# Will this change to a Trainium2 kernel pass its check?

The kernel runs 4 model parts in a row (eva02, gmlpl, whispd, pythia410) on the 8 cores of one Trainium2 chip. It is written with Tile and Bass and kept as a source tree under src/, which a build step joins into one file. The check builds it, runs it in the instruction-level simulator with the race detector on, and compares the outputs with a reference. The source before the change passes.

## The change

~~~diff
--- a/src/common/constants.py
+++ b/src/common/constants.py
@@ -10,9 +10,9 @@
         self.power = zone.take("power", [128, 1], F32)
         self.ones = zone.take("ones_row", [1, 128], BF16)
         self.prime = zone.take("prime", [1, 1], F32)
-        self.many = zone.take("ones_rows", [32, 128], BF16)
-        self.even = zone.take("even", [32, 16], BF16)
-        self.odd = zone.take("odd", [1, 16], BF16)
+        self.many = zone.take("ones_rows", [48, 128], BF16)
+        self.even = zone.take("even", [48, 16], BF16)
+        self.odd = zone.take("odd", [48, 16], BF16)
         nc.gpsimd.memset(self.ident32[:], 1.0)
         nc.gpsimd.affine_select(out=self.ident32[:], in_=self.ident32[:], pattern=[[-1, 128]], compare_op=Alu.is_equal, fill=0.0, base=0, channel_multiplier=1)
         nc.vector.tensor_copy(self.ident[:], self.ident32[:])
--- a/src/common/own.py
+++ b/src/common/own.py
@@ -18,7 +18,7 @@
 def add_rows(env, s, k, ps, land, n, a, picks=None):
     for b in range(n):
         for h in range(2):
-            mm = env.nc.tensor.matmul(ps[h], lhsT=picks[:, b, :] if picks else pick(k, n, b, a), rhs=land[:, b, ps.cols(h)], start=False, stop=b == n - 1)
+            mm = env.nc.tensor.matmul(ps[h], lhsT=picks[:, b, :] if picks is not None else pick(k, n, b, a), rhs=land[:, b, ps.cols(h)], start=False, stop=b == n - 1)
     return [s.pe(mm)] * 2
 def sum_rows(env, s, k, ps, land, n, a, seeds):
     seed_rows(env, s, ps, seeds)
--- a/src/eva02/ffn.py
+++ b/src/eva02/ffn.py
@@ -1,8 +1,6 @@
 from concourse.mybir import AluOpType as Alu
 from concourse.mybir import ActivationFunctionType as Act
-from src.common import shared_stats
 from src.common.section import wait
-from src.common.warm import BANK, prime
 from src.eva02 import config as c
 class Gate:
     def __init__(self, env, s, p, k, w, pair_of, free=None):
@@ -50,29 +48,6 @@
         return self.statistics(i, self.product(i, silu))
     def activate(self, i):
         return self.multiply(i, self.silu(i))
-class LastSlot:
-    def __init__(self, env, p, k, w, pair):
-        self.env, self.p, self.k, self.w, self.pair, self.i = env, p, k, w, pair, w.n - 1
-    def start(self, s):
-        self.gate = Gate(self.env, s, self.p, self.k, self.w, {self.i: self.pair})
-        self.gate.biases()
-        for kt in range(c.KT):
-            self.gate.block(kt)
-        prime(self.env, s, self.k, Act.Silu)
-        s.keep([self.gate.done[self.i], self.gate.silu(self.i)], self.env.arena.pairs[self.pair])
-    def multiply(self, s):
-        self.gate.s = s
-        self.made = self.gate.multiply(self.i, None)
-        return self.made
-    def turn_out(self, s):
-        t = s.used[BANK] = shared_stats.turn_out(self.env, s, self.k, self.w.hst, self.w.st_rows, BANK, self.made, s.used.get(BANK))
-        s.keep(t, *self.env.arena.homes([BANK]))
-def normalize(env, s, w, mv_ready):
-    wait(env.nc.vector, mv_ready)
-    for i in range(w.n):
-        t = s.dve(env.nc.vector.tensor_scalar(out=w.hid[:, i, :], in0=w.hid[:, i, :], scalar1=w.mv[:, i, 0:1], scalar2=w.mv[:, i, 1:2], op0=Alu.subtract, op1=Alu.mult))
-    s.keep(t, w.mv, w.hid)
-    return t
 def turn_hidden(env, s, p, k, w, i, bank, ready, on_act):
     nc, cols = env.nc, slice(i * 128, (i + 1) * 128)
     ps = env.arena.bank16(bank, c.FFK * 128, c.FFW).rearrange("p (j n) -> p j n", j=c.FFK)
--- a/src/eva02/own.py
+++ b/src/eva02/own.py
@@ -33,27 +33,28 @@
 def low(env, s, w):
     t = s.pool(env.nc.gpsimd.tensor_tensor(out=w.xo[:], in0=w.x1[:], in1=high(w.x1), op=Alu.subtract))
     s.keep(t, w.x1, w.xo)
-def scale(env, s, p, k, w, bank):
-    nc, n = env.nc, w.own
-    mean, r, shift = (w.mv[:, i:i + 1] for i in range(3))
-    t = power(env, s, r, c.EPS, k.power[:n], s.dve(nc.vector.bn_aggr(out=w.mv[:, 0:2], in_=w.st_own[:])))
+def scale(env, s, p, k, w, bank, slots):
+    nc, rows = env.nc, slice(16 * slots.start, 16 * slots.stop)
+    n = rows.stop - rows.start
+    mean, r, shift = (w.mv[rows, i:i + 1] for i in range(3))
+    t = power(env, s, r, c.EPS, k.power[rows], s.dve(nc.vector.bn_aggr(out=w.mv[rows, 0:2], in_=w.st_own[rows])))
     s.keep(t, w.st_own, k.power)
     wait(nc.vector, t)
-    s.dve(nc.vector.tensor_scalar(out=w.diag[:, 0, :], in0=k.ident[:n, :n], scalar1=r, scalar2=None, op0=Alu.mult))
+    s.dve(nc.vector.tensor_scalar(out=w.diag[rows, 0, :n], in0=k.ident[rows, rows], scalar1=r, scalar2=None, op0=Alu.mult))
     wait(nc.vector, s.dve(nc.vector.tensor_scalar(out=shift, in0=mean, scalar1=r, scalar2=-1.0, op0=Alu.mult, op1=Alu.mult)))
-    t = s.dve(nc.vector.tensor_scalar(out=w.diag[:, 1, :], in0=k.ident[:n, :n], scalar1=shift, scalar2=None, op0=Alu.mult))
+    t = s.dve(nc.vector.tensor_scalar(out=w.diag[rows, 1, :n], in0=k.ident[rows, rows], scalar1=shift, scalar2=None, op0=Alu.mult))
     s.keep(t, w.mv)
-    rows, lin = env.arena.bank(bank, n), env.arena.bank(bank, 64 + n, 16)[:, 64:]
+    spread, lin = env.arena.bank(bank, n), env.arena.bank(bank, 64 + n, 16)[:, 64:]
     wait(nc.tensor, t, s.used.get(bank))
-    nc.tensor.matmul(rows, lhsT=k.many[:n, :], rhs=w.diag[:, 0, :], start=True, stop=True)
-    nc.tensor.matmul(lin, lhsT=k.even[:n, :], rhs=w.diag[:, 1, :], start=True, stop=False)
-    t = s.pe(nc.tensor.matmul(lin, lhsT=k.odd[:], rhs=k.ones[:, :n], start=False, stop=True))
-    s.keep(t, w.diag, k.many, k.even, k.odd, k.ones)
+    nc.tensor.matmul(spread, lhsT=k.many[rows, :], rhs=w.diag[rows, 0, :n], start=True, stop=True)
+    nc.tensor.matmul(lin, lhsT=k.even[rows, :], rhs=w.diag[rows, 1, :n], start=True, stop=False)
+    t = s.pe(nc.tensor.matmul(lin, lhsT=k.odd[rows, :], rhs=k.ident[rows, rows], start=False, stop=True))
+    s.keep(t, w.diag, k.many, k.even, k.odd, k.ident)
     wait(nc.vector, t)
-    for b in range(w.n):
-        s.dve(nc.vector.tensor_tensor(out=w.pick[:, b, :], in0=pick(k, w.n, b), in1=rows, op=Alu.mult))
-    t = s.used[bank] = s.dve(nc.vector.tensor_copy(w.lin[:], lin))
-    s.keep(t, w.pick, w.lin, k.picks[16][0], *env.arena.homes([bank]))
+    for i, b in enumerate(slots):
+        s.dve(nc.vector.tensor_tensor(out=w.pick[:, b, :n], in0=pick(k, len(slots), i), in1=spread, op=Alu.mult))
+    t = s.used[bank] = s.dve(nc.vector.tensor_copy(w.lin[:, rows], lin))
+    s.keep(t, w.pick, w.lin, k.ident, k.picks[16][0], *env.arena.homes([bank]))
 def gain_and_bias(env, s, p, k, banks, free):
     nc, a = env.nc, env.arena
     wait(nc.vector, free)
@@ -72,17 +73,15 @@
     s.keep(u, p.gbrow)
 def seed_ffn(env, s, p, k, w, pair, whole):
     eye = k.ident[:32, :32]
-    seeds = [(k.ones[:, :32], p.brow[1])]
+    seeds = [(k.ones[:, :32], p.brow[1]), (w.lin[:, :32], p.gb)] + [(eye, high(w.x1)), (eye, w.xo)] * whole
+    t = seed_rows(env, s, Halves(env.arena, pair, 32, 512), seeds)
+    s.keep(t, p.brow[1], w.lin, p.gb, k.ones, env.arena.pairs[pair])
     if whole:
-        seeds += [(eye, high(w.x1)), (eye, w.xo), (w.lin[:], p.gb)]
-    t = seed_rows(env, s, Halves(env.arena, pair, 32, 512), seeds)
-    s.keep(t, p.brow[1], k.ones, env.arena.pairs[pair])
-    if whole:
-        s.keep(t, w.x1, w.xo, w.lin, p.gb, k.ident)
+        s.keep(t, w.x1, w.xo, k.ident)
 def sum_ffn(env, s, k, w, pair):
-    ps, picks = Halves(env.arena, pair, 32, 512), getattr(w, "pick", None)
-    ticks = add_rows(env, s, k, ps, w.land, 2, 16, picks)
-    s.keep(ticks[-1], w.land, picks or k.picks[16][0])
+    ps = Halves(env.arena, pair, 32, 512)
+    ticks = add_rows(env, s, k, ps, w.land, 2, 16, w.pick)
+    s.keep(ticks[-1], w.land, w.pick)
     return ps, ticks
 def add_residual(env, s, w, ps, ticks, rows=slice(0, 32)):
     for h in range(2):
@@ -92,9 +91,9 @@
     return t
 def rest(env, s, p, k, w, pair):
     ps = Halves(env.arena, pair, 16, 512)
-    seed_rows(env, s, ps, [(k.ones[:, :16], p.brow[1])])
-    ticks = add_rows(env, s, k, ps, w.land[:, 2:3, :], 1, 16)
-    s.keep(ticks[-1], w.land, k.picks[16][0], p.brow[1], k.ones)
+    seed_rows(env, s, ps, [(k.ones[:, :16], p.brow[1]), (w.lin[:, 32:48], p.gb)])
+    ticks = add_rows(env, s, k, ps, w.land[:, 2:3, :], 1, 16, w.pick[:, 2:3, :16])
+    s.keep(ticks[-1], w.land, w.pick, w.lin, p.gb, p.brow[1], k.ones)
     add_residual(env, s, w, ps, ticks, slice(32, 48))
 def copy_out(env, s, w, ps, ready, pair):
     for h in range(2):
--- a/src/eva02/pieces.py
+++ b/src/eva02/pieces.py
@@ -1,28 +1,56 @@
+from concourse.mybir import AluOpType as Alu
 from concourse.mybir import ActivationFunctionType as Act
 from src.common.section import wait
 from src.eva02 import config as c
 class Pieces:
     def __init__(self, env, p, k, w):
-        self.env, self.nc, self.p, self.k, self.w = env, env.nc, p, k, w
+        self.env, self.nc, self.p, self.k, self.w, self.last = env, env.nc, p, k, w, w.n - 1
     def down(self, fill):
         for j in range(c.FFK):
-            fill.add(lambda s, bank, j=j: self.turn_hidden(s, bank, j))
-        for i in range(self.w.n - 1):
+            fill.add(lambda s, bank, j=j: self.turn_hidden(s, bank, (j,), range(self.last)))
+        for i in range(self.last):
             for h in range(2):
                 fill.add(lambda s, bank, i=i, h=h: self.down_half(s, bank, i, h), needs=i + h == 0)
     def rest(self, fill):
+        for g in range(2):
+            fill.add(lambda s, bank, g=g: self.gate_half(s, bank, g))
+        fill.add(lambda s, bank: self.turn_hidden(s, bank, range(c.FFK), (self.last,)), needs=True)
         for h in range(2):
-            fill.add(lambda s, bank, h=h: self.down_half(s, bank, self.w.n - 1, h))
-    def turn_hidden(self, s, bank, j):
-        nc, p, w = self.nc, self.p, self.w
-        ps = self.env.arena.bank16(bank, w.n * 128, c.FFW)
-        for i in range(w.n):
-            tr = nc.tensor.transpose(ps[:, i * 128:(i + 1) * 128], w.hid[:, i, j * c.FFW:(j + 1) * c.FFW], self.k.ident[:])
+            fill.add(lambda s, bank, h=h: self.down_half(s, bank, self.last, h), needs=h == 0)
+    def gate_half(self, s, bank, g):
+        nc, p, w, i = self.nc, self.p, self.w, self.last
+        ps = self.env.arena.bank(bank, c.FF)
+        nc.tensor.matmul(ps, lhsT=self.k.ones[:], rhs=p.bgu[:, g, :], start=True, stop=False)
+        for kt in range(c.KT):
+            mm = nc.tensor.matmul(ps, lhsT=w.ht[:, kt, i * 128:(i + 1) * 128], rhs=p.wgu[:, kt, g, :], start=False, stop=kt == c.KT - 1)
+        t = s.pe(mm)
+        s.keep(t, w.ht, p.wgu, p.bgu, self.k.ones)
+        yield
+        silu = p.silu[0]
+        if g == 0:
+            wait(nc.scalar, t)
+            u = self.made = s.act(nc.scalar.activation(out=silu[:], in_=ps, func=Act.Silu))
+            self.section = s
+            s.keep(u, silu)
+            return u
+        wait(nc.vector, t, self.made if s is self.section else None)
+        u = s.dve(nc.vector.tensor_tensor(out=w.hid[:, i, :], in0=ps, in1=silu[:], op=Alu.mult))
+        wait(nc.vector, u)
+        v = s.dve(nc.vector.bn_stats(out=w.hst[:, i, :], in_=w.hid[:, i, :]))
+        s.keep(v, w.hid, w.hst, silu)
+        return v
+    def turn_hidden(self, s, bank, blocks, slots):
+        nc, p, w, n = self.nc, self.p, self.w, len(slots) * 128
+        ps = self.env.arena.bank16(bank, len(blocks) * n, c.FFW).rearrange("p (j n) -> p j n", n=n)
+        for at, j in enumerate(blocks):
+            for b, i in enumerate(slots):
+                tr = nc.tensor.transpose(ps[:, at, b * 128:(b + 1) * 128], w.hid[:, i, j * c.FFW:(j + 1) * c.FFW], self.k.ident[:])
         t = s.pe(tr)
+        s.keep(t, w.hid, self.k.ident)
         yield
         wait(nc.scalar, t)
-        u = s.act(nc.scalar.activation(out=w.hidt[:, j, :], in_=ps, func=Act.Identity, scale=p.cols2("g_hid", j), bias=p.cols2("b_hid", j)))
-        s.keep(t, w.hid, self.k.ident)
+        for at, j in enumerate(blocks):
+            u = s.act(nc.scalar.activation(out=w.hidt[:, j, slots[0] * 128:slots[0] * 128 + n], in_=ps[:, at, :], func=Act.Identity, scale=p.cols2("g_hid", j)))
         s.keep(u, w.hidt, p.cols2.cols)
         return u
     def down_half(self, s, bank, i, h):
--- a/src/eva02/plan.py
+++ b/src/eva02/plan.py
@@ -1,7 +1,6 @@
 from src.common.arena import F32
 from src.common.columns import Columns
 from src.common.norm import NormBuffers, STATS
-from src.common.shared_stats import landing
 from src.eva02 import config as c
 class Plan:
     def __init__(self, env, k):
@@ -66,16 +65,11 @@
         self.ln = NormBuffers(zone, f"e_ln2_{w}", own, c.D, k.power)
         self.hid = t(f"e_hid_{w}", [128, n, c.FF])
         self.hst = t(f"e_hst_{w}", [128, n, STATS], F32)
-        if w == "a":
-            self.st_own = t("e_st_own", [own, 8, STATS], F32)
-            self.mv = t("e_mv_a", [own, 3], F32)
-            self.diag = t("e_diag", [own, 2, own])
-            self.pick = t("e_pick", [128, n, own])
-            self.lin = t("e_lin", [16, own])
-        else:
-            self.st_rows = t(f"e_str_{w}", [n * STATS, 128], F32)
-            self.st_all = landing(zone, f"e_sta_{w}", n)
-            self.mv = t(f"e_mv_{w}", [128, n, 2], F32)
+        self.st_own = t(f"e_st_own_{w}", [own, 8, STATS], F32)
+        self.mv = t(f"e_mv_{w}", [own, 3], F32)
+        self.diag = t(f"e_diag_{w}", [own, 2, 32])
+        self.pick = t(f"e_pick_{w}", [128, n, 32])
+        self.lin = t(f"e_lin_{w}", [16, own])
         self.hidt = t(f"e_hidt_{w}", [c.FFW, c.FFK, n * 128])
         self.out = env.arena["link"].take(f"e_out_{w}", [own, c.D])
 
--- a/src/eva02/steps.py
+++ b/src/eva02/steps.py
@@ -1,5 +1,4 @@
 from concourse.mybir import ActivationFunctionType as Act
-from src.common import shared_stats
 from src.common.rows import turn_slots
 from src.common.section import Section, wait
 from src.common.warm import prime, warm
@@ -93,10 +92,6 @@
 def gate(env, k, p, wave, slots, pair_of):
     with Section(env, f"eva_gate_{wave}") as s:
         gate_slots(env, s, k, p, p.w[wave], slots, pair_of)
-def gate_last(env, last):
-    with Section(env, "eva_gate_last") as s:
-        last.start(s)
-        env.rank_on(env.nc.vector)
 def gate_and_down(env, k, p, pair):
     w, wb, pairs = p.w["a"], p.w["b"], env.arena.pairs
     with Section(env, "eva_gate_a") as s:
@@ -117,21 +112,13 @@
             ffn.down_slot(env, s, p, w, i, i, turned[i], hid[i])
         s.keep(own.sum_attention(env, s, k, wb, pair), pairs[pair])
         own.gain_and_bias(env, s, p, k, (6, 7), turned)
-def scale(env, k, p):
-    with Section(env, "eva_scale") as s:
-        env.fill.put(s, 1)
-        own.scale(env, s, p, k, p.w["a"], 6)
+def scale(env, k, p, wave, slots, bank, pieces=0):
+    with Section(env, f"eva_scale_{wave}") as s:
+        env.fill.put(s, pieces)
+        own.scale(env, s, p, k, p.w[wave], bank, slots)
 def seeds(env, k, p, pair):
     with Section(env, "eva_seeds") as s:
         own.seed_ffn(env, s, p, k, p.w["a"], pair, True)
-def collect_hidden(env, k, p, wave):
-    w = p.w[wave]
-    with Section(env, f"eva_norm_{wave}") as s:
-        done, mv = shared_stats.collect(env, s, k, w.st_all, w.mv, w.n, 6, c.EPS)
-        s.keep(done, env.arena.pairs[3])
-        s.keep(mv, w.mv)
-        env.fill.put(s, 1)
-        warm(env, s, k, 2)
 def finish(env, k, p, wave, pair, norm, idle=0):
     w = p.w[wave]
     with Section(env, f"eva_out_{wave}") as s:
--- a/src/gmlpl/steps.py
+++ b/src/gmlpl/steps.py
@@ -5,20 +5,15 @@
 from src.common.warm import prime, warm
 from src.gmlpl import config as c
 from src.gmlpl import output, project, spatial
-def project_in(env, k, p, wave, last):
+def project_in(env, k, p, wave):
     w, pairs = p.w[wave], env.arena.pairs
     with Section(env, f"gmlp_in_{wave}") as s:
         prime(env, s, k, Act.Gelu_apprx_tanh)
         v = project.GateHalf(env, s, p, k, w)
-        env.fill.put(s, 1)
-        used = last.multiply(s)
-        def ahead():
-            v.biases()
-            last.turn_out(s)
-        ready = turn_slots(env, s, k, w.rows, w.ht, (4, 5, 6), p.cols, "g_a", "b_a", (1, 3, 5), v.block, extra=ahead)
+        ready = turn_slots(env, s, k, w.rows, w.ht, (4, 5, 6), p.cols, "g_a", "b_a", (1, 3, 5), v.block, extra=v.biases)
         s.keep(ready, p.cols.cols)
         st = v.activate()
-        spatial.turn_positions(env, s, p, k, (2, 3, 4, 5), [ready, used])
+        spatial.turn_positions(env, s, p, k, (2, 3, 4, 5), ready)
         t = shared_stats.turn_out(env, s, k, w.vst, w.st_rows, 6, st, ready)
         s.keep(t, pairs[3])
 def project_main(env, k, p, wave):
@@ -31,15 +26,12 @@
         done, mv = shared_stats.collect(env, s, k, w.st_all, w.mv, w.n, 6, c.EPS)
         s.keep(done, env.arena.pairs[3])
         spatial.norm_gate(env, s, p, w, mv)
-def mix(env, k, p, between):
+def mix(env, k, p):
     w, pairs = p.w["a"], env.arena.pairs
     with Section(env, "gmlp_mix_a") as s:
         ps_done, mv = shared_stats.collect(env, s, k, w.st_all, w.mv, w.n, 6, c.EPS)
         s.keep(ps_done, pairs[3])
-        done = between(s)
-        warm(env, s, k, 3)
-        wait(env.nc.tensor, done)
-        env.fill.put(s, 3, (7, 3, 2))
+        env.fill.put(s, 5, (7, 3, 2))
         warm(env, s, k, 1)
         normed = spatial.norm_gate(env, s, p, w, mv)
         mixed = spatial.mix(env, s, p, k, w, (4, 5, 6), normed, ps_done)
--- a/src/schedule.py
+++ b/src/schedule.py
@@ -10,7 +10,6 @@
 from src.eva02 import load as eload
 from src.eva02 import steps as eva
 from src.eva02.attention import Pipeline
-from src.eva02.ffn import LastSlot, normalize
 from src.eva02.pieces import Pieces as EvaPieces
 from src.eva02.plan import Plan as EvaPlan
 from src.gmlpl import config as gc
@@ -34,6 +33,7 @@
 ZONES = (("const", 1792), ("front", 43520), ("main", 22528), ("wave_a", 33920), ("wave_b", 44288), ("side", 58496), ("link", 8192))
 ORDERED = {mybir.EngineType.PE, mybir.EngineType.Activation, mybir.EngineType.DVE, mybir.EngineType.Pool}
 TO_DRAM = "R (b a) d -> S b (R a) d"
+STATS_TO_OWNERS = "R (S a) b s -> S (b a) R s"
 def program(env, k, stream, e, g, w, q):
     ea, eb, ga, gb = e.w["a"], e.w["b"], g.w["a"], g.w["b"]
     pipe = Pipeline(env, e, k, 2)
@@ -65,7 +65,7 @@
         m.scatter(eb.part[:], a=16)
     with meet(env, "a", ea.st_own[:], ea.land[:]) as m:
         eva.gate_and_down(env, k, e, 2)
-        m.scatter(ea.hst[:], "R (S a) b s -> S (b a) R s", a=16)
+        m.scatter(ea.hst[:], STATS_TO_OWNERS, a=16)
         m.scatter(ea.part[:], a=16)
     eva.low(env, e, "a")
     with meet(env, "b", e.gb[:], eb.rows[0][:]) as m:
@@ -73,7 +73,7 @@
         eva.own_norm(env, k, e, "b", 2)
         m.gather(eb.xn[0][:], SPREAD, a=16)
     env.fill.urge(g.cols.piece(env, k.ident))
-    eva.scale(env, k, e)
+    eva.scale(env, k, e, "a", range(2), 6, pieces=1)
     eva.pieces(env, k, 2, (7, 0))
     eva.seeds(env, k, e, 1)
     gload.wout(env, g, stream, after=ea.land)
@@ -84,27 +84,25 @@
     with meet(env, "b", env.y0[0:2]) as m:
         m.gather(ea.out[:], TO_DRAM, a=16)
     eva.gate(env, k, e, "b", [0], (0, 2))
-    last = LastSlot(env, e, k, eb, 1)
-    with meet(env, "a", eb.st_all[:], ga.st_all[:]) as m:
-        eva.gate(env, k, e, "b", [1], (0, 2))
-        eva.gate_last(env, last)
-        gmlp.project_in(env, k, g, "a", last)
-        m.gather(eb.st_rows[:], stats_of(eb.st_all))
+    with meet(env, "a", ga.st_all[:]) as m:
+        gmlp.project_in(env, k, g, "a")
         m.gather(ga.st_rows[:], stats_of(ga.st_all))
     wenter.residual_rows(env, w)
     wload.output_weights(env, w, stream, "o", after=ga.st_all)
     pload.down(env, q, stream, 0)
     gmlp.project_main(env, k, g, "a")
-    eva.collect_hidden(env, k, e, "b")
+    eva.gate(env, k, e, "b", [1], (0, 0))
     down = EvaPieces(env, e, k, eb)
     down.down(env.fill)
-    with meet(env, "a", w.land[:, 0, :], ga.land[:], w.xb[:], env.y1[0:2], eb.land[:, 0:2, :], w.mg[:]) as m:
-        gmlp.mix(env, k, g, lambda s: normalize(env, s, eb, None))
+    with meet(env, "a", eb.st_own[0:32], w.land[:, 0, :], ga.land[:], w.xb[:], env.y1[0:2], eb.land[:, 0:2, :], w.mg[:]) as m:
+        m.scatter(eb.hst[:, 0:2, :], STATS_TO_OWNERS, a=16)
+        gmlp.mix(env, k, g)
         m.scatter(g.part3[:], whisp.TO_OWNERS, a=wc.OWN)
         gmlp.partials(env, k, g)
         m.scatter(ga.part[:], a=16)
         whisp.enter_rows(env, k, w, g.bout, 1)
         m.gather(w.y1[:], whisp.TO_ALL)
+        eva.scale(env, k, e, "b", range(2), 6)
         eva.pieces(env, k, 2, (7, 5))
         gmlp.finish(env, k, g, "a", ea.out, 1)
         m.gather(ga.out[:], TO_DRAM, a=16)
@@ -115,14 +113,16 @@
         pload.keys(env, q, stream, pcache.CHUNKS[:3], after=w.xn)
         m.gather(w.mix[:], STATS)
     down.rest(env.fill)
-    enter = Enter(env, g, k, gb)
-    with meet(env, "a", gb.rows[0][:], w.pays[:]) as m:
+    with meet(env, "a", gb.rows[0][:], w.pays[:], eb.st_own[32:48]) as m:
         norm = OwnNorm(env, gb)
         eva.finish(env, k, e, "b", 2, norm)
         whisp.cross_enter(env, k, w, lambda s: norm.apply(s, eb.out, None))
         m.gather(gb.xn[0][:], SPREAD, a=16)
         whisp.cross_attend(env, k, w)
         m.scatter(w.pay[:], "R (S a) n -> S a R n", a=wc.OWN)
+        eva.pieces(env, k, len(env.fill.left), (7, 6))
+        m.scatter(eb.hst[:, 2:3, :], STATS_TO_OWNERS, a=16)
+    enter = Enter(env, g, k, gb)
     wload.output_weights(env, w, stream, "co", after=w.mixt)
     pload.keys(env, q, stream, pcache.CHUNKS[3:])
     pload.down(env, q, stream, 1)
@@ -148,6 +148,7 @@
         m.gather(w.y2own[:], whisp.TO_ALL)
     pload.values(env, q, stream, 0, after=w.y)
     with meet(env, "b", env.y0[2:5]) as m:
+        eva.scale(env, k, e, "b", range(2, 3), 6)
         eva.finish_rest(env, k, e, 1)
         m.gather(eb.out[:], TO_DRAM, a=16)
     pcache.tables(env, q)
~~~

## Review

The change moves the eva02 wave b statistics from gathered tiles to owner rows. Which files exist in src, so that the memory, semaphore and fill code can be found?

~~~text
$ wc -l src/*
     1 src/NAME
   206 src/build.py
    42 src/common/arena.py
    52 src/common/columns.py
    41 src/common/constants.py
    19 src/common/env.py
    20 src/common/exchange.py
    61 src/common/norm.py
    32 src/common/own.py
    28 src/common/rows.py
    60 src/common/section.py
    38 src/common/shared_stats.py
    22 src/common/stream.py
    44 src/common/warm.py
   148 src/eva02/attention.py
    23 src/eva02/config.py
   112 src/eva02/ffn.py
   160 src/eva02/front.py
    25 src/eva02/load.py
   104 src/eva02/own.py
    39 src/eva02/pieces.py
    80 src/eva02/plan.py
   155 src/eva02/steps.py
    13 src/gmlpl/config.py
    13 src/gmlpl/enter.py
    19 src/gmlpl/load.py
    30 src/gmlpl/output.py
    98 src/gmlpl/pieces.py
    51 src/gmlpl/plan.py
    45 src/gmlpl/project.py
    54 src/gmlpl/spatial.py
    63 src/gmlpl/steps.py
     9 src/main.py
    73 src/pythia410/attention.py
    31 src/pythia410/cache.py
    21 src/pythia410/config.py
    20 src/pythia410/load.py
    43 src/pythia410/output.py
    62 src/pythia410/plan.py
    75 src/pythia410/project.py
    36 src/pythia410/steps.py
   181 src/schedule.py
    68 src/whispd/block.py
    26 src/whispd/config.py
    87 src/whispd/cross_attention.py
    12 src/whispd/enter.py
    38 src/whispd/ffn.py
    26 src/whispd/load.py
    88 src/whispd/plan.py
    79 src/whispd/self_attention.py
    51 src/whispd/source.py
   100 src/whispd/steps.py
  3024 total
~~~

The listing showed 51 source files, with src/schedule.py at 181 lines and src/common/constants.py at 41. What stands in src/schedule.py, in which order, and which zones does it set?

~~~text
$ cat -n src/schedule.py | sed -n '28,107p'
28	from src.whispd import config as wc
29	from src.whispd import enter as wenter
30	from src.whispd import load as wload
31	from src.whispd import steps as whisp
32	from src.whispd.plan import Plan as WhispPlan
33	from src.whispd.source import Source
34	ZONES = (("const", 1792), ("front", 43520), ("main", 22528), ("wave_a", 33920), ("wave_b", 44288), ("side", 58496), ("link", 8192))
35	ORDERED = {mybir.EngineType.PE, mybir.EngineType.Activation, mybir.EngineType.DVE, mybir.EngineType.Pool}
36	TO_DRAM = "R (b a) d -> S b (R a) d"
37	def program(env, k, stream, e, g, w, q):
38	    ea, eb, ga, gb = e.w["a"], e.w["b"], g.w["a"], g.w["b"]
39	    pipe = Pipeline(env, e, k, 2)
40	    e.cols2.clear(env)
41	    w.cols.clear(env)
42	    eload.first(env, e, stream)
43	    wload.mask(env, w)
44	    wload.small(env, w, stream, e.cols2.loads())
45	    wload.source(env, w, stream)
46	    eload.second(env, e, stream)
47	    eva.project(env, k, e, pipe)
48	    Source(env, w, k, env.fill)
49	    eload.third(env, e, stream)
50	    wload.ffn_weights(env, w, stream)
51	    with meet(env, "a", ea.land[:]) as m:
52	        eva.attend(env, pipe, 4, turn_over=(e.cols2, w.cols))
53	        m.scatter(ea.part[:], a=16)
54	    gload.win(env, g, stream, after=ea.land)
55	    k.select(env)
56	    with meet(env, "a", *[r[:] for r in ea.rows]) as m:
57	        eva.attend(env, pipe, 3)
58	        eva.own_rows(env, k, e, pipe)
59	        for part in ea.xn:
60	            m.gather(part[:], SPREAD, a=16)
61	    gload.rows(env, g, stream, after=ea.rows[-1])
62	    wload.attention_weights(env, w, stream)
63	    with meet(env, "b", eb.land[:]) as m:
64	        eva.attend(env, pipe)
65	        m.scatter(eb.part[:], a=16)
66	    with meet(env, "a", ea.st_own[:], ea.land[:]) as m:
67	        eva.gate_and_down(env, k, e, 2)
68	        m.scatter(ea.hst[:], "R (S a) b s -> S (b a) R s", a=16)
69	        m.scatter(ea.part[:], a=16)
70	    eva.low(env, e, "a")
71	    with meet(env, "b", e.gb[:], eb.rows[0][:]) as m:
72	        m.gather(e.gbrow[:], whisp.TO_ALL)
73	        eva.own_norm(env, k, e, "b", 2)
74	        m.gather(eb.xn[0][:], SPREAD, a=16)
75	    env.fill.urge(g.cols.piece(env, k.ident))
76	    eva.scale(env, k, e)
77	    eva.pieces(env, k, 2, (7, 0))
78	    eva.seeds(env, k, e, 1)
79	    gload.wout(env, g, stream, after=ea.land)
80	    with meet(env, "a", *[r[:] for r in ga.rows]) as m:
81	        eva.finish(env, k, e, "a", 1, OwnNorm(env, ga))
82	        for part in ga.xn:
83	            m.gather(part[:], SPREAD, a=16)
84	    with meet(env, "b", env.y0[0:2]) as m:
85	        m.gather(ea.out[:], TO_DRAM, a=16)
86	    eva.gate(env, k, e, "b", [0], (0, 2))
87	    last = LastSlot(env, e, k, eb, 1)
88	    with meet(env, "a", eb.st_all[:], ga.st_all[:]) as m:
89	        eva.gate(env, k, e, "b", [1], (0, 2))
90	        eva.gate_last(env, last)
91	        gmlp.project_in(env, k, g, "a", last)
92	        m.gather(eb.st_rows[:], stats_of(eb.st_all))
93	        m.gather(ga.st_rows[:], stats_of(ga.st_all))
94	    wenter.residual_rows(env, w)
95	    wload.output_weights(env, w, stream, "o", after=ga.st_all)
96	    pload.down(env, q, stream, 0)
97	    gmlp.project_main(env, k, g, "a")
98	    eva.collect_hidden(env, k, e, "b")
99	    down = EvaPieces(env, e, k, eb)
100	    down.down(env.fill)
101	    with meet(env, "a", w.land[:, 0, :], ga.land[:], w.xb[:], env.y1[0:2], eb.land[:, 0:2, :], w.mg[:]) as m:
102	        gmlp.mix(env, k, g, lambda s: normalize(env, s, eb, None))
103	        m.scatter(g.part3[:], whisp.TO_OWNERS, a=wc.OWN)
104	        gmlp.partials(env, k, g)
105	        m.scatter(ga.part[:], a=16)
106	        whisp.enter_rows(env, k, w, g.bout, 1)
107	        m.gather(w.y1[:], whisp.TO_ALL)
~~~

How are the tiles many, even and odd filled, and does the fill cover the taller shapes of the change?

~~~text
$ cat -n src/common/constants.py | sed -n '1,41p'
1	from concourse import bass
2	from concourse.mybir import AluOpType as Alu
3	from src.common.arena import BF16, F32
4	from src.common.env import AX
5	class Constants:
6	    def __init__(self, env, zone):
7	        nc = env.nc
8	        self.ident = zone.take("ident", [128, 128], BF16)
9	        self.ident32 = zone.take("ident32", [128, 128], F32)
10	        self.power = zone.take("power", [128, 1], F32)
11	        self.ones = zone.take("ones_row", [1, 128], BF16)
12	        self.prime = zone.take("prime", [1, 1], F32)
13	        self.many = zone.take("ones_rows", [32, 128], BF16)
14	        self.even = zone.take("even", [32, 16], BF16)
15	        self.odd = zone.take("odd", [1, 16], BF16)
16	        nc.gpsimd.memset(self.ident32[:], 1.0)
17	        nc.gpsimd.affine_select(out=self.ident32[:], in_=self.ident32[:], pattern=[[-1, 128]], compare_op=Alu.is_equal, fill=0.0, base=0, channel_multiplier=1)
18	        nc.vector.tensor_copy(self.ident[:], self.ident32[:])
19	        nc.vector.memset(self.ones[:], 1.0)
20	        nc.vector.memset(self.power[:], -0.5)
21	        nc.vector.memset(self.many[:], 1.0)
22	        for tile, first in ((self.even, 0), (self.odd, 1)):
23	            nc.vector.memset(tile[:], 0.0)
24	            nc.vector.memset(tile[:, first::2], 1.0)
25	        self.picks, self.own = {}, {}
26	        for a, width, at in ((16, 80, 32), (12, 12, 0), (6, 6, 0)):
27	            wide = zone.take(f"pick{a}", [8 * a, width], BF16)
28	            self.picks[a] = (wide, at)
29	            if width > a:
30	                nc.vector.memset(wide[:], 0.0)
31	            with nc.allow_low_precision("0 and 1 only"):
32	                nc.vector.tensor_reduce(out=wide[:, at:at + a], in_=self.ident[:8 * a, :8 * a].rearrange("p (r j) -> p j r", r=8), axis=AX.X, op=Alu.add)
33	        for a in (12, 6):
34	            self.own[a] = zone.take(f"own{a}", [8 * a, a], BF16)
35	        self.half = zone.take("half", [96, 48], BF16)
36	    def select(self, env):
37	        nc = env.nc
38	        me = env.rank_on(nc.gpsimd)
39	        for a, tile in self.own.items():
40	            nc.gpsimd.tensor_copy(tile[:], self.ident[:8 * a, bass.ds(me * a, a)])
41	        nc.gpsimd.tensor_copy(self.half[:], self.ident[:96, bass.ds(me // 4 * 48, 48)])
~~~

The schedule lines 34 to 107 and the constants file were shown: many, even and odd are filled by whole-tile memsets, so the taller shapes are filled too. How does the rest of src/schedule.py order the wave b down pieces, the finishes and the plan building?

~~~text
$ cat -n src/schedule.py | sed -n '108,181p'
108	        eva.pieces(env, k, 2, (7, 5))
109	        gmlp.finish(env, k, g, "a", ea.out, 1)
110	        m.gather(ga.out[:], TO_DRAM, a=16)
111	        whisp.self_norm(env, k, w)
112	        m.scatter(eb.part[:, 0:2, :], a=16)
113	        whisp.self_attend(env, k, w)
114	        eva.store(env, ea)
115	        pload.keys(env, q, stream, pcache.CHUNKS[:3], after=w.xn)
116	        m.gather(w.mix[:], STATS)
117	    down.rest(env.fill)
118	    enter = Enter(env, g, k, gb)
119	    with meet(env, "a", gb.rows[0][:], w.pays[:]) as m:
120	        norm = OwnNorm(env, gb)
121	        eva.finish(env, k, e, "b", 2, norm)
122	        whisp.cross_enter(env, k, w, lambda s: norm.apply(s, eb.out, None))
123	        m.gather(gb.xn[0][:], SPREAD, a=16)
124	        whisp.cross_attend(env, k, w)
125	        m.scatter(w.pay[:], "R (S a) n -> S a R n", a=wc.OWN)
126	    wload.output_weights(env, w, stream, "co", after=w.mixt)
127	    pload.keys(env, q, stream, pcache.CHUNKS[3:])
128	    pload.down(env, q, stream, 1)
129	    pload.attention_weights(env, q, stream, after=w.pays)
130	    with meet(env, "a", w.xn[:]) as m:
131	        whisp.join(env, k, w, enter)
132	        m.gather(w.xn2[:], whisp.TO_ALL)
133	    pload.up(env, q, stream, after=w.xn)
134	    pload.values(env, q, stream, 1)
135	    pload.bias_rows(env, q, stream)
136	    gmlp.store(env, ga)
137	    eva.columns(env, k, q.cols)
138	    pythia.turn_keys(env, k, q, pcache.CHUNKS[:3], warmers=3)
139	    with meet(env, "a", gb.st_all[:], w.land[:, 0, :], eb.land[:, 2:3, :], w.y[:]) as m:
140	        m.gather(gb.st_rows[:], stats_of(gb.st_all))
141	        whisp.feed_forward(env, k, w, lambda s: pcache.clear(env, s, q))
142	        m.scatter(w.pd[:], whisp.TO_OWNERS, a=wc.OWN)
143	        m.scatter(eb.part[:, 2:3, :], a=16)
144	        whisp.seed_finish(env, k, w)
145	        gmlp.norm_gate(env, k, g, "b")
146	        pythia.turn_keys(env, k, q, pcache.CHUNKS[3:], (4, 5), (0, 1, 2))
147	        whisp.finish(env, k, w)
148	        m.gather(w.y2own[:], whisp.TO_ALL)
149	    pload.values(env, q, stream, 0, after=w.y)
150	    with meet(env, "b", env.y0[2:5]) as m:
151	        eva.finish_rest(env, k, e, 1)
152	        m.gather(eb.out[:], TO_DRAM, a=16)
153	    pcache.tables(env, q)
154	    GmlpPieces(env, g, k, gb).output(env.fill)
155	    eva.pieces(env, k, 3)
156	    with meet(env, "a", gb.land[:], q.land[:, 0, :], env.y1[2:4], q.y[:]) as m:
157	        pythia.tokens(env, k, q, w.y)
158	        eva.pieces(env, k, len(env.fill.left))
159	        m.scatter(gb.part[:], a=16)
160	        whisp.store(env, w)
161	        eva.store(env, eb)
162	        pythia.attend(env, k, q, lambda s: own_rows(env, s, g, k, gb, eb.out, 1))
163	        m.scatter(q.part[:], whisp.TO_OWNERS, a=pc.OWN)
164	        m.gather(gb.out[:], TO_DRAM, a=16)
165	        pythia.finish(env, k, q)
166	        m.gather(q.yown[:], whisp.TO_ALL)
167	    gmlp.store(env, gb)
168	    pythia.store(env, q)
169	def run(tc, ins, outs):
170	    env = Env(tc, ins, outs, ZONES)
171	    nc = env.nc
172	    env.y0 = nc.dram_tensor("y0_all", [ec.SLOTS, 128, ec.D], dt.bfloat16, addr_space="Shared")
173	    env.y1 = nc.dram_tensor("y1_all", [gc.TILES, 128, gc.D], dt.bfloat16, addr_space="Shared")
174	    with tc.manual_schedule(engines=ORDERED):
175	        k = Constants(env, env.arena["const"])
176	        stream, env.fill = Stream(env), Fill(env)
177	        e, g = EvaPlan(env, k), GmlpPlan(env, k)
178	        env.block_diagonal = env.arena["wave_a"].end - 9216
179	        w = WhispPlan(env, k)
180	        q = PythiaPlan(env, k)
181	        program(env, k, stream, e, g, w, q)
~~~

The constants lines showed the const zone tiles but not their allocator. How does take place tiles?

~~~text
$ cat -n src/common/arena.py | sed -n '1,42p'
1	from concourse import mybir
2	BF16, F32, U8 = mybir.dt.bfloat16, mybir.dt.float32, mybir.dt.uint8
3	WIDTH = {BF16: 2, F32: 4, U8: 1}
4	BASE = 16512
5	TOP = 229312
6	HOME = (0, 0, 1, 1, 2, 2, 3, 4)
7	class Zone:
8	    def __init__(self, nc, name, start, end):
9	        self.nc, self.name, self.start, self.end, self.at, self.high = nc, name, start, end, start, start
10	    def take(self, name, shape, dtype=BF16):
11	        size = WIDTH[dtype]
12	        for n in shape[1:]:
13	            size *= n
14	        size = (size + 31) // 32 * 32
15	        assert self.at + size <= self.end, f"zone {self.name}: {name} needs {size} bytes, {self.end - self.at} left"
16	        tensor = self.nc.alloc_sbuf_tensor_at(name, list(shape), dtype, offset=self.at)
17	        self.at += size
18	        self.high = max(self.high, self.at)
19	        return tensor
20	    def rewind(self, to=None):
21	        self.at = self.start if to is None else to
22	class Arena:
23	    def __init__(self, nc, zones):
24	        self.nc = nc
25	        assert nc.sbuf_base <= BASE
26	        self.slab = nc.alloc_sbuf_tensor("arena", [128, TOP - nc.sbuf_base], U8)
27	        at, self.zones = BASE, {}
28	        for name, size in zones:
29	            self.zones[name] = Zone(nc, name, at, at + size)
30	            at += size
31	        assert at <= TOP, f"zones reach {at - TOP} bytes past the end"
32	        self.pairs = [nc.alloc_psum_tensor(f"banks{i}", [128, 1 + (i < 3), 512], F32) for i in range(5)]
33	    def __getitem__(self, name):
34	        return self.zones[name]
35	    def homes(self, banks):
36	        return [self.pairs[i] for i in sorted({HOME[b] for b in banks})]
37	    def bank(self, i, n=512, rows=128):
38	        return self.pairs[HOME[i]][:rows, i % 2 if i < 6 else 0, :n]
39	    def bank16(self, i, n=1024, rows=128):
40	        return self.pairs[HOME[i]][:].bitcast(BF16)[:rows, i % 2 if i < 6 else 0, :n]
41	    def pair(self, i, n=512, rows=128):
42	        return self.pairs[i][:rows, :, :n]
~~~

The schedule lines did not show the eva02 plan, whose wave b tiles change. What tiles lie in the wave zones, with which shapes?

~~~text
$ cat -n src/eva02/plan.py | sed -n '1,80p'
1	from src.common.arena import F32
2	from src.common.columns import Columns
3	from src.common.norm import NormBuffers, STATS
4	from src.common.shared_stats import landing
5	from src.eva02 import config as c
6	class Plan:
7	    def __init__(self, env, k):
8	        a, s = env.arena, env.src
9	        t = a["front"].take
10	        self.x = [t(f"e_x{i}", [128, c.D]) for i in range(c.SLOTS)]
11	        self.xn = [t(f"e_xn{i}", [128, c.D]) for i in range(c.SLOTS)]
12	        self.ht = t("e_ht", [128, c.KT, c.TOKENS])
13	        self.wk, self.wq, self.wv = (t(f"e_w{n}", [128, c.KT, c.COLS]) for n in "kqv")
14	        self.cs = t("e_cs", [128, 2, c.SLOTS, 32])
15	        self.csx = t("e_csx", [128, 2, c.SLOTS, 128])
16	        self.ga16 = t("e_ga16", [128, 2, c.KT])
17	        self.ga = t("e_ga", [128, 2, c.KT], F32)
18	        self.raw = t("e_rawk", [128, c.TOKENS])
19	        self.ln1 = [NormBuffers(a["front"], f"e_ln1_{i}", 128, c.D, k.power) for i in range(c.SLOTS)]
20	        self.turnsin = [t("e_turnsin0", [128, c.TOKENS])]
21	        a["front"].rewind()
22	        self.wgu = t("e_wgu", [128, c.KT, 2, c.FF])
23	        self.wdown = t("e_wdown", [c.FFW, c.FFK, c.D])
24	        t = a["main"].take
25	        self.brow = [None, t("e_brow1", [1, c.D])]
26	        self.bgu = t("e_bgu", [1, 2, c.FF])
27	        self.silu = [t(f"e_silu{i}", [128, c.FF]) for i in range(2)]
28	        vec = [(n, s("eva02_" + n), 128) for n in ("g_m", "b_m")] + [(n, s("eva02_" + n), c.FFW) for n in ("g_hid", "b_hid")]
29	        self.cols2 = Columns(env, a["main"], "e2", 6, vec)
30	        env.main_free = a["main"].at
31	        self.brow[0] = t("e_brow0", [1, c.D])
32	        self.cos = t("e_cos", [128, c.TOKENS])
33	        self.sin = t("e_sin", [128, c.TOKENS])
34	        self.rot = t("e_rot", [128, 128])
35	        self.turnsin.append(t("e_turnsin1", [128, 384]))
36	        self.bq8 = t("e_bq8", [128, 1], F32)
37	        self.kk = t("e_kk", [128, c.TOKENS])
38	        self.v = t("e_v", [128, c.SLOTS, c.COLS])
39	        self.neg = [t(f"e_neg{i}", [128, 1], F32) for i in range(2)]
40	        self.sum = [t(f"e_sum{i}", [128, 1], F32) for i in range(2)]
41	        self.p = [t(f"e_p{i}", [128, c.TOKENS]) for i in range(2)]
42	        self.pt = [t(f"e_pt{i}", [128, c.TOKENS]) for i in range(2)]
43	        self.wo = t("e_wo", [128, c.D])
44	        env.eva_part_end = {}
45	        self.w = {w: Wave(env, a["wave_" + w], k, w) for w in c.WAVES}
46	        self.gbcol = t("e_gbcol", [c.FFW, c.FFK, 2])
47	        self.gbrow = a["wave_a"].take("e_gbrow", [2, c.D])
48	        self.gb = a["wave_a"].take("e_gb", [16, c.D])
49	        self.cols = Columns(env, a["main"], "e", 6, [(n, s("eva02_" + n), 128) for n in ("b_q", "b_k", "b_v")])
50	class Wave:
51	    def __init__(self, env, zone, k, w):
52	        t, n, own = zone.take, len(c.WAVES[w]), c.own_rows(w)
53	        self.name, self.slots, self.own, self.n = w, c.WAVES[w], own, n
54	        self.land = t(f"e_land_{w}", [128, n, c.D])
55	        parts, width = range(c.PARTS[w]), c.D // c.PARTS[w]
56	        self.rows = [t(f"e_rows{i}_{w}", [128, n, width]) for i in parts]
57	        self.ht = t(f"e_ht2_{w}", [128, c.KT, n * 128])
58	        self.part = t(f"e_part_{w}", [128, n, c.D])
59	        env.eva_part_end[w] = zone.at
60	        self.raw = t(f"e_raw_{w}", [128, n * 128])
61	        self.q = t(f"e_q_{w}", [128, n * 128])
62	        self.mixt = t(f"e_mixt_{w}", [128, n * 128])
63	        self.xo = t(f"e_xo_{w}", [own, c.D])
64	        self.x1 = t(f"e_x1_{w}", [own, c.D], F32)
65	        self.xn = [t(f"e_xn2{i}_{w}", [own, width]) for i in parts]
66	        self.ln = NormBuffers(zone, f"e_ln2_{w}", own, c.D, k.power)
67	        self.hid = t(f"e_hid_{w}", [128, n, c.FF])
68	        self.hst = t(f"e_hst_{w}", [128, n, STATS], F32)
69	        if w == "a":
70	            self.st_own = t("e_st_own", [own, 8, STATS], F32)
71	            self.mv = t("e_mv_a", [own, 3], F32)
72	            self.diag = t("e_diag", [own, 2, own])
73	            self.pick = t("e_pick", [128, n, own])
74	            self.lin = t("e_lin", [16, own])
75	        else:
76	            self.st_rows = t(f"e_str_{w}", [n * STATS, 128], F32)
77	            self.st_all = landing(zone, f"e_sta_{w}", n)
78	            self.mv = t(f"e_mv_{w}", [128, n, 2], F32)
79	        self.hidt = t(f"e_hidt_{w}", [c.FFW, c.FFK, n * 128])
80	        self.out = env.arena["link"].take(f"e_out_{w}", [own, c.D])
~~~

The eva02 plan put e_gb and e_gbrow in wave_a and wgu in front, so late reads of them may meet other tiles. The schedule builds the pythia plan last and loads its weights during the whispd phase. Which zones and offsets do those tiles take?

~~~text
$ cat -n src/pythia410/plan.py | sed -n '1,62p'
1	from src.common.arena import F32
2	from src.common.columns import Columns
3	from src.common.norm import NormBuffers
4	from src.pythia410 import config as c
5	class Plan:
6	    def __init__(self, env, k):
7	        a, s = env.arena, env.src
8	        zone = a["wave_a"]
9	        zone.rewind()
10	        self.kt = zone.take("p_kt", [128, c.B, c.KEYS])
11	        self.kc = [zone.take(f"p_kc{i}", [128, c.CHUNK, c.COLS]) for i in range(c.B // c.CHUNK)]
12	        assert zone.at <= env.block_diagonal
13	        zone.rewind(env.block_diagonal)
14	        self.qd = zone.take("p_qd", [128, c.B, 2 * c.B])
15	        a["front"].rewind()
16	        self.vc = [a["front"].take(f"p_vc{i}", [128, n, c.COLS]) for i, n in enumerate(c.SPLIT)]
17	        self.wdown = [None, a["front"].take("p_wdown1", [128, c.FK, c.D // 2])]
18	        assert a["front"].at <= env.gmlp_weights
19	        a["front"].rewind(env.gmlp_positions[0])
20	        self.wdown[0] = a["front"].take("p_wdown0", [128, c.FK, c.D // 2])
21	        assert a["front"].at <= env.gmlp_positions[1]
22	        zone = a["side"]
23	        zone.rewind()
24	        t = zone.take
25	        self.wqkv = t("p_wqkv", [128, c.KT, 3, c.COLS])
26	        self.wo = t("p_wo", [128, c.D])
27	        self.bqkv = t("p_bqkv", [1, 3, c.COLS])
28	        self.cs = t("p_cs", [c.B, 2, c.ROT])
29	        self.tab = t("p_tab", [c.B, 2, 4, c.ROT])
30	        self.ha = t("p_ha", [128, c.KT, c.B])
31	        self.hm = t("p_hm", [128, c.KT, c.B])
32	        vec = [(n, s("pythia410_" + n), 128) for n in ("g_a", "b_a", "g_m", "b_m", "b_up")]
33	        self.cols = Columns(env, zone, "p", 6, vec)
34	        assert zone.at <= env.whisp_kept
35	        zone.rewind(env.whisp_source[0])
36	        self.brow = [t(f"p_brow{i}", [1, c.D]) for i in range(2)]
37	        assert zone.at <= env.whisp_source[1]
38	        zone.rewind(env.whisp_outputs)
39	        self.wup = t("p_wup", [128, c.KT, c.FF])
40	        self.hid = t("p_hid", [128, c.FK, c.B])
41	        zone = a["main"]
42	        zone.rewind(env.main_free)
43	        t = zone.take
44	        self.part = t("p_part", [c.B, c.D])
45	        self.land = t("p_land", [c.B, 1, c.D])
46	        assert zone.at <= env.whisp_y[0]
47	        zone.rewind(env.whisp_y[1])
48	        self.x = t("p_x", [c.B, c.D])
49	        self.xn = t("p_xn", [c.B, c.D])
50	        self.ln = NormBuffers(zone, "p_ln", c.B, c.D, k.power)
51	        self.rt = t("p_rt", [c.B, 4, 4, c.ROT], F32)
52	        self.qkv = t("p_qkv", [c.B, 3, c.COLS])
53	        self.vt = t("p_vt", [128, c.B])
54	        self.neg = t("p_neg", [2 * c.B, 1], F32)
55	        self.sum = t("p_sum", [2 * c.B, 1], F32)
56	        self.p = t("p_p", [2 * c.B, c.KEYS])
57	        self.pt = t("p_pt", [128, 2 * c.B])
58	        self.pn = t("p_pn", [1, 2 * c.B])
59	        self.new = t("p_new", [128, c.B], F32)
60	        self.mixt = t("p_mixt", [128, c.B])
61	        self.yown = t("p_yown", [c.OWN, c.D])
62	        self.y = t("p_y", [c.B, c.D])
~~~

The eva02 shapes depend on D, FF, FFK, FFW, KT and the wave lists. What are the constants in the eva02 config file?

~~~text
$ grep -rnE '^[A-Z][A-Z0-9_, ]* = |^def |return ' src/eva02/config.py
1:ORDER = (1, 2, 3, 4, 0)
2:SLOTS = len(ORDER)
3:TOKENS = 128 * SLOTS
4:D = 1024
5:KT = D // 128
6:HEADS = 2
7:HD = 64
8:COLS = HEADS * HD
9:FF = 336
10:FFK, FFW = 3, 112
11:EPS = 1e-6
12:PARTS = {"a": 2, "b": 1}
13:WAVES = {"a": (0, 1), "b": (2, 3, 4)}
14:ALL8 = ("core_a", "core_b", "hbm")
15:SHARDS = {
22:def own_rows(wave):
23:    return 16 * len(WAVES[wave])
~~~

The plans placed e_gb in wave_a behind the wave a tiles, and p_qd at block_diagonal, 9216 bytes before the zone end. When does src write or read qd?

~~~text
$ grep -rnE 'qd\b|block_diagonal|^B, |^B =|def clear|\bB\b.*=' src
src/schedule.py:178:        env.block_diagonal = env.arena["wave_a"].end - 9216
src/common/columns.py:14:    def clear(self, env):
src/whispd/plan.py:80:        t, start = zone.take, env.block_diagonal
src/pythia410/config.py:4:B = 48
src/pythia410/output.py:7:    ps = env.arena.bank(bank, c.FK * c.B).rearrange("p (m b) -> p m b", m=c.FK)
src/pythia410/output.py:17:    ps = env.arena.bank(bank, c.FK * c.B).rearrange("p (m b) -> p m b", m=c.FK)
src/pythia410/project.py:28:        ps = env.arena.bank16(bank, c.KT * c.B).rearrange("p (k b) -> p k b", k=c.KT)
src/pythia410/project.py:50:    nc.tensor.matmul(ps, lhsT=k.ones[:, :c.B], rhs=p.bqkv[:].rearrange("p a n -> p (a n)"), start=True, stop=False)
src/pythia410/plan.py:12:        assert zone.at <= env.block_diagonal
src/pythia410/plan.py:13:        zone.rewind(env.block_diagonal)
src/pythia410/plan.py:14:        self.qd = zone.take("p_qd", [128, c.B, 2 * c.B])
src/pythia410/attention.py:8:    ps = env.arena.bank16(bank, 3 * c.B).rearrange("p (a b) -> p a b", a=3)
src/pythia410/attention.py:13:    flat, step = p.qd[:].rearrange("p b n -> p (b n)"), 2 * c.B + 1
src/pythia410/attention.py:22:    s.keep(u, p.qd, p.kt)
src/pythia410/attention.py:29:        mm = nc.tensor.matmul(ps, lhsT=p.qd[:, b, :], rhs=p.kt[:, b, :], start=b == 0, stop=b == c.B - 1)
src/pythia410/attention.py:31:    s.keep(t, p.qd, p.kt)
src/pythia410/attention.py:54:    ps = env.arena.bank(banks[0], 2 * c.B).rearrange("p (b h) -> p b h", h=2)
src/pythia410/attention.py:61:        mm = nc.tensor.matmul(ps[:, b, :], lhsT=p.vc[part][:, at, :], rhs=p.pt[:, b::c.B], start=True, stop=True)
src/pythia410/attention.py:65:        u = s.dve(nc.vector.tensor_tensor(out=p.new[rows, :], in0=new[rows, h * c.B:(h + 1) * c.B], in1=p.vt[rows, :], op=Alu.mult))
src/pythia410/cache.py:25:def clear(env, s, p):
src/pythia410/cache.py:26:    s.keep(s.dve(env.nc.vector.memset(p.qd[:], 0.0)), p.qd)
~~~

The plans named NormBuffers and STATS without their sizes, and these set the offset of e_gb. What do the norm buffers take?

~~~text
$ cat -n src/common/norm.py | sed -n '1,61p'
1	from concourse.mybir import AluOpType as Alu
2	from src.common.arena import F32
3	from src.common.section import wait
4	STATS = 6
5	def chunks(n, most=512):
6	    parts = -(-n // most)
7	    while n % parts:
8	        parts += 1
9	    return parts, n // parts
10	class NormBuffers:
11	    def __init__(self, zone, name, rows, n, power):
12	        self.power = power
13	        parts, _ = chunks(n)
14	        self.rows = rows
15	        self.st = zone.take(f"{name}_st", [rows, parts, STATS], F32)
16	        self.mv = zone.take(f"{name}_mv", [rows, 2], F32)
17	def power(env, s, x, eps, power, ready, busy=False):
18	    nc = env.nc
19	    engine, mark = (nc.gpsimd, s.pool) if busy else (nc.vector, s.dve)
20	    wait(engine, ready)
21	    wait(nc.gpsimd, mark(engine.tensor_scalar(out=x, in0=x, scalar1=eps, scalar2=None, op0=Alu.add)))
22	    return s.pool(nc.gpsimd.tensor_tensor(out=x, in0=x, in1=power, op=Alu.pow))
23	def row_stats(env, s, buf, src, eps, ready=None, busy=False):
24	    nc = env.nc
25	    if not isinstance(src, list):
26	        parts, width = chunks(src.shape[-1])
27	        src = [(src[:, i * width:(i + 1) * width], ready) for i in range(parts)]
28	    buf.read = []
29	    for i, (piece, tick) in enumerate(src):
30	        wait(nc.vector, tick)
31	        t = s.dve(nc.vector.bn_stats(out=buf.st[:, i, :], in_=piece))
32	        buf.read.append(t)
33	    wait(nc.vector, t)
34	    t = buf.aggregated = s.dve(nc.vector.bn_aggr(out=buf.mv[:], in_=buf.st[:]))
35	    t = power(env, s, buf.mv[:, 1:2], eps, buf.power[:buf.rows, :], t, busy)
36	    s.keep(t, buf.st, buf.mv, buf.power)
37	    return t
38	def row_apply(env, s, buf, out, src, ready, free=None):
39	    nc = env.nc
40	    wait(nc.vector, ready, free)
41	    t = s.dve(nc.vector.tensor_scalar(out=out, in0=src, scalar1=buf.mv[:, 0:1], scalar2=buf.mv[:, 1:2], op0=Alu.subtract, op1=Alu.mult))
42	    s.keep(t, buf.mv)
43	    return t
44	def row_apply_parts(env, s, buf, outs, src, ready):
45	    wait(env.nc.vector, ready)
46	    at = 0
47	    for out in outs:
48	        n = out.shape[-1]
49	        t = s.dve(env.nc.vector.tensor_scalar(out=out[:], in0=src[:, at:at + n], scalar1=buf.mv[:, 0:1], scalar2=buf.mv[:, 1:2], op0=Alu.subtract, op1=Alu.mult))
50	        s.keep(t, out)
51	        at += n
52	    s.keep(t, buf.mv)
53	    return t
54	def row_norm(env, s, bufs, jobs, eps):
55	    stats, out = [], []
56	    for i, (src, _, ready) in enumerate(jobs):
57	        stats.append(row_stats(env, s, bufs[i], src, eps, ready))
58	        if i:
59	            out.append(row_apply(env, s, bufs[i - 1], jobs[i - 1][1], jobs[i - 1][0], stats[i - 1]))
60	    out.append(row_apply(env, s, bufs[len(jobs) - 1], jobs[-1][1], jobs[-1][0], stats[-1]))
61	    return out
~~~

The schedule hands pcache.clear to feed_forward at line 141, before finish_rest at line 151. The clear function sets the whole of p_qd to zero at once, and p_qd covers the last 9216 bytes of wave_a, where e_gb lies. Do the steps of whispd call it inside feed_forward?

~~~text
$ cat -n src/whispd/steps.py | sed -n '38,100p'
38	        beside(s)
39	def cross_attend(env, k, p):
40	    a = env.arena
41	    with Section(env, "whisp_cross") as s:
42	        ps = Halves(a, 0, c.T, 384)
43	        ticks = back(env, s, ps, p.mixt, p.wo, None)
44	        s.keep(ticks[-1], p.mixt, p.wo)
45	        t = norm_sum(env, s, p.ln[1], ps, ticks, p.hi, p.xn)
46	        env.fill.put(s, 2, (7, 5))
47	        ready = turn(env, s, p, k, p.xn, p.ht, (4, 6), "g_c", "b_c", t)
48	        warm(env, s, k, 1)
49	        low = low_part(env, s, ps, p.hi, p.lo)
50	        s.keep(ready, p.xn)
51	        prime(env, s, k, Act.Exp)
52	        qs, = heads_t(env, s, p, p.ht, ready, (p.q, p.wcq, (2, 3), "b_cq", 0.125, None))
53	        s.keep(s.now("pe"), p.wcq, p.ht)
54	        warm(env, s, k, 1)
55	        cross_attention.attend(env, s, p, k, [qs, low, ready])
56	def join(env, k, p, other):
57	    a = env.arena
58	    with Section(env, "whisp_join") as s:
59	        prime(env, s, k, Act.Exp)
60	        env.fill.put(s, 2, (7, 6))
61	        ps = Halves(a, 0, c.OWN, 384)
62	        mine = k.own[c.OWN][:]
63	        seed_rows(env, s, ps, [(k.ones[:, :c.OWN], p.brow[1]), (mine, p.hi), (mine, p.lo)])
64	        def beside():
65	            prime(env, s, k, Act.Gelu_apprx_tanh)
66	            env.fill.put(s, 1)
67	        u = cross_attention.weigh(env, s, p, 4, cross_attention.join(env, s, p, k, beside))
68	        ticks = back(env, s, ps, p.cmixt, p.wco, u)
69	        s.keep(ticks[-1], p.cmixt, p.wco, p.brow[1], p.hi, p.lo, k.own[c.OWN], k.ones)
70	        t = norm_sum(env, s, p.ln[2], ps, ticks, p.oh, p.xn2)
71	        env.fill.put(s, len(env.fill.left), (6, 7))
72	        low = low_part(env, s, ps, p.oh, p.ol)
73	        other.out(s, 5, other.stats(s))
74	        s.keep(t, p.xn2)
75	        s.keep(low, a.pairs[0])
76	def feed_forward(env, k, p, beside):
77	    with Section(env, "whisp_ffn") as s:
78	        ready = turn(env, s, p, k, p.xn, p.ht, (4, 6), "g_m", "b_m", None)
79	        beside(s)
80	        warm(env, s, k, 3)
81	        s.keep(s.now("pe"), p.xn)
82	        prime(env, s, k, Act.Gelu_apprx_tanh)
83	        hid = ffn.up(env, s, p, (0, 1, 2), ready)
84	        warm(env, s, k, 2)
85	        ffn.down_partial(env, s, p, 2, hid, ready)
86	        s.keep(hid, env.arena.pairs[0], env.arena.pairs[1])
87	def seed_finish(env, k, p):
88	    with Section(env, "whisp_seed") as s:
89	        eye = k.ident[:c.OWN, :c.OWN]
90	        t = seed_rows(env, s, Halves(env.arena, 0, c.OWN, 384), [(k.ones[:, :c.OWN], p.brow[2]), (eye, p.oh), (eye, p.ol)])
91	        s.keep(t, p.oh, p.ol, p.brow[2], k.ident, k.ones, env.arena.pairs[0])
92	def finish(env, k, p):
93	    with Section(env, "whisp_out") as s:
94	        ps = Halves(env.arena, 0, c.OWN, 384)
95	        warm(env, s, k, 4)
96	        ticks = add_rows(env, s, k, ps, p.land, 1, c.OWN)
97	        s.keep(ticks[-1], p.land, k.picks[c.OWN][0])
98	        copy_halves(env, s, ps, ticks, p.y2own)
99	def store(env, p):
100	    env.nc.sync.dma_start(out=env.outs[2][:, :], in_=p.y[:])
~~~

Lines 76 to 79 of src/whispd/steps.py run beside inside feed_forward, so the memset of p_qd precedes finish_rest. Where e_gb is read and written decides whether the overlay by p_qd matters. Which lines of src use it?

~~~text
$ grep -rnE 'SRC\b.*=|SRC, |\.gb\b|\bST = ' src
src/schedule.py:71:    with meet(env, "b", e.gb[:], eb.rows[0][:]) as m:
src/whispd/config.py:12:SRC = 768
src/whispd/config.py:13:ST = SRC // 128
src/build.py:13:SRC = Path(__file__).resolve().parent
src/eva02/plan.py:48:        self.gb = a["wave_a"].take("e_gb", [16, c.D])
src/eva02/own.py:77:        seeds += [(eye, high(w.x1)), (eye, w.xo), (w.lin[:], p.gb)]
src/eva02/own.py:81:        s.keep(t, w.x1, w.xo, w.lin, p.gb, k.ident)
~~~

By the printed sizes e_gb lies inside p_qd, which is zeroed before the new read in rest. Whether the simulator itself reports that read was not shown. Does the check fail, and under which name?

## Verdict

1. The change drops the gathered wave b statistics. Owner rows now scale w.pick and w.lin, so finish b and rest seed PSUM from p.gb. Before, p.gb was read only in seed_ffn with whole=True (src/eva02/own.py 77 and 81), for wave a.
2. Placement in wave_a, bytes from its start: land to hidt of wave a end at 29696, e_gbrow holds 29696 to 31744, and e_gb holds 31744 to 33792. p_qd starts at 33920 - 9216 = 24704 and takes 48 x 96 x 2 = 9216 bytes, so it covers e_gb.
3. feed_forward (line 141) calls pcache.clear, which memsets all of p_qd. finish_rest (line 151) then reads p.gb. In program order the read follows the memset and finds another tensor's zeros. This risk weighs most and likely fires.
4. wgu: the pieces are drained inside the meeting of line 119, before the down and values loads of lines 128, 134 and 149.
5. Taller constants are filled whole. Wave b shrinks or stays near its size, likely no memory failure.
6. Still open: the simulator's report of such a read, and cycles from gate_half.

Forecast: bad read.

## The check

~~~text
tile_stack_eva02_gmlpl_whispd_pythia410.py: 50 modules, 2845 lines
E   concourse.bass_interp.WorkerFailure: Worker process crashed during simulation: 1 (exit code 1), 2 (exit code 1), 3 (exit code 1), 4 (exit code 1), 5 (exit code 1), 6 (exit code 1), 8 (exit code 1)
E   Worker 1 raised RuntimeError: Attempt to read data for sbuf tensor timed_kernel/e_gb_225 (id: 122) accessed memory that's potentially conflicting with
E     - timed_kernel/p_qd_343 (debug: Some(OpDebugInfo(OpDebugInfoData { op_name: None, tensorizer_id: None, filename: Some("tile_stack_eva02_gmlpl_whispd_pythia410.py"), lineno: Some(106), bass_funcname: Some("common_arena__Zone.take"), kernel_name: Some("test_tile_stack_eva02_gmlpl_whispd_pythia410:timed_kernel"), 
E    [len(self.mem_ids) = 273]
E   caused by RuntimeError: in instruction I-3217: OpDebugInfo(OpDebugInfoData { op_name: None, tensorizer_id: None, filename: Some("tile_stack_eva02_gmlpl_whispd_pythia410.py"), lineno: Some(821), bass_funcname: Some("common_own__seed_rows"), kernel_name: Some("test_tile_stack_eva02_gmlpl_whispd_pythia410:timed_kernel"), 
E   (The other workers' errors are in this exception's `raised`, and on stderr.)
1 failed
~~~

## Finding the cause

The output showed that seed_rows reads e_gb after p_qd overwrote its bytes, on worker 1. A zone that is not rewound over e_gb would keep it. Which lines of src take or rewind in the wave zones?

~~~text
$ grep -rnE 'wave_|rewind|\.take\b|link' src
src/gmlpl/plan.py:10:        t = a["front"].take
src/gmlpl/plan.py:21:        t = a["link"].take
src/gmlpl/plan.py:28:        self.cols = Columns(env, a["link"], "g", 6, vec)
src/gmlpl/plan.py:30:            a["wave_" + w].rewind()
src/gmlpl/plan.py:31:        self.w = {w: Wave(env, a["wave_" + w], k, w, env.eva_part_end[w]) for w in c.WAVES}
src/gmlpl/plan.py:32:        self.part3 = a["wave_a"].take("g_part3", [96, c.D])
src/gmlpl/plan.py:35:        t, n = zone.take, len(c.WAVES[w])
src/gmlpl/plan.py:50:        zone.rewind(max(zone.at, clear))
src/schedule.py:33:ZONES = (("const", 1792), ("front", 43520), ("main", 22528), ("wave_a", 33920), ("wave_b", 44288), ("side", 58496), ("link", 8192))
src/schedule.py:179:        env.block_diagonal = env.arena["wave_a"].end - 9216
src/common/norm.py:15:        self.st = zone.take(f"{name}_st", [rows, parts, STATS], F32)
src/common/norm.py:16:        self.mv = zone.take(f"{name}_mv", [rows, 2], F32)
src/common/arena.py:20:    def rewind(self, to=None):
src/common/constants.py:8:        self.ident = zone.take("ident", [128, 128], BF16)
src/common/constants.py:9:        self.ident32 = zone.take("ident32", [128, 128], F32)
src/common/constants.py:10:        self.power = zone.take("power", [128, 1], F32)
src/common/constants.py:11:        self.ones = zone.take("ones_row", [1, 128], BF16)
src/common/constants.py:12:        self.prime = zone.take("prime", [1, 1], F32)
src/common/constants.py:13:        self.many = zone.take("ones_rows", [48, 128], BF16)
src/common/constants.py:14:        self.even = zone.take("even", [48, 16], BF16)
src/common/constants.py:15:        self.odd = zone.take("odd", [48, 16], BF16)
src/common/constants.py:27:            wide = zone.take(f"pick{a}", [8 * a, width], BF16)
src/common/constants.py:34:            self.own[a] = zone.take(f"own{a}", [8 * a, a], BF16)
src/common/constants.py:35:        self.half = zone.take("half", [96, 48], BF16)
src/common/columns.py:10:        self.rows = zone.take(f"{prefix}_rows", [n, 128], BF16)
src/common/columns.py:11:        self.cols = zone.take(f"{prefix}_cols", [128, n], F32)
src/common/shared_stats.py:17:    return zone.take(name, [8 * cols, 128] if 8 * cols <= 128 else [cols, 8, 128], F32)
src/whispd/plan.py:8:        t = a["side"].take
src/whispd/plan.py:26:        a["side"].rewind(at)
src/whispd/plan.py:33:        a["side"].rewind(at)
src/whispd/plan.py:47:        zone.rewind(env.main_free)
src/whispd/plan.py:48:        t = zone.take
src/whispd/plan.py:51:        zone.rewind(at)
src/whispd/plan.py:54:        zone.rewind(at)
src/whispd/plan.py:57:        zone.rewind(after)
src/whispd/plan.py:62:        zone.rewind(at)
src/whispd/plan.py:79:        zone = env.arena["wave_a"]
src/whispd/plan.py:80:        t, start = zone.take, env.block_diagonal
src/whispd/plan.py:81:        zone.rewind(start)
src/whispd/plan.py:83:        zone.rewind(start)
(70 lines in all)
~~~

The output named p_qd as the tensor in conflict with e_gb. Where does check.log give the instruction of the failing read?

~~~text
$ grep -rnE 'potentially conflicting|in instruction|raised|overlap' check.log
17:RuntimeError: in instruction I-3217: OpDebugInfo(OpDebugInfoData { op_name: None, tensorizer_id: None, filename: Some("tile_stack_eva02_gmlpl_whispd_pythia410.py"), lineno: Some(821), bass_funcname: Some("common_own__seed_rows"), kernel_name: Some("test_tile_stack_eva02_gmlpl_whisp
33:RuntimeError: Attempt to read data for sbuf tensor timed_kernel/e_gb_225 (id: 122) accessed memory that's potentially conflicting with
37:RuntimeError: in instruction I-3217: OpDebugInfo(OpDebugInfoData { op_name: None, tensorizer_id: None, filename: Some("tile_stack_eva02_gmlpl_whispd_pythia410.py"), lineno: Some(821), bass_funcname: Some("common_own__seed_rows"), kernel_name: Some("test_tile_stack_eva02_gmlpl_whisp
53:RuntimeError: Attempt to read data for sbuf tensor timed_kernel/e_gb_225 (id: 122) accessed memory that's potentially conflicting with
57:RuntimeError: in instruction I-3217: OpDebugInfo(OpDebugInfoData { op_name: None, tensorizer_id: None, filename: Some("tile_stack_eva02_gmlpl_whispd_pythia410.py"), lineno: Some(821), bass_funcname: Some("common_own__seed_rows"), kernel_name: Some("test_tile_stack_eva02_gmlpl_whisp
73:RuntimeError: Attempt to read data for sbuf tensor timed_kernel/e_gb_225 (id: 122) accessed memory that's potentially conflicting with
77:RuntimeError: in instruction I-3217: OpDebugInfo(OpDebugInfoData { op_name: None, tensorizer_id: None, filename: Some("tile_stack_eva02_gmlpl_whispd_pythia410.py"), lineno: Some(821), bass_funcname: Some("common_own__seed_rows"), kernel_name: Some("test_tile_stack_eva02_gmlpl_whisp
93:RuntimeError: Attempt to read data for sbuf tensor timed_kernel/e_gb_225 (id: 122) accessed memory that's potentially conflicting with
97:RuntimeError: in instruction I-3217: OpDebugInfo(OpDebugInfoData { op_name: None, tensorizer_id: None, filename: Some("tile_stack_eva02_gmlpl_whispd_pythia410.py"), lineno: Some(821), bass_funcname: Some("common_own__seed_rows"), kernel_name: Some("test_tile_stack_eva02_gmlpl_whisp
113:RuntimeError: Attempt to read data for sbuf tensor timed_kernel/e_gb_225 (id: 122) accessed memory that's potentially conflicting with
117:RuntimeError: in instruction I-3217: OpDebugInfo(OpDebugInfoData { op_name: None, tensorizer_id: None, filename: Some("tile_stack_eva02_gmlpl_whispd_pythia410.py"), lineno: Some(821), bass_funcname: Some("common_own__seed_rows"), kernel_name: Some("test_tile_stack_eva02_gmlpl_whis
133:RuntimeError: Attempt to read data for sbuf tensor timed_kernel/e_gb_225 (id: 122) accessed memory that's potentially conflicting with
[cut]
~~~

The log repeats the same failing read, in seed_rows, with e_gb as the tensor read. The source lists gmlpl tiles rewinding the wave zones, whispd returning to wave_a, and p_qd in wave_a. Does the check pass when e_gb lies behind the wave b tiles instead?

The message names a read of e_gb by seed_rows that finds bytes of p_qd. p_qd takes the last 9216 bytes of wave_a (offsets 24704 to 33920), and e_gb lies at 31744 to 33792. Before the change, e_gb was read only by the wave a seeds, before p_qd was cleared. The change adds (w.lin[:, 32:48], p.gb) to the seeds of rest in src/eva02/own.py. feed_forward clears p_qd first through pcache.clear, and finish_rest reads e_gb afterwards. In wave_b the eva02 tiles end at 40224, so e_gb would take 40224 to 42272 of 44288 bytes. The gmlpl plan rewinds wave_b to its start before it takes its own tiles there. Their sizes were not printed; likely they end below e_gb, so that nothing would overlay it.

~~~diff
--- a/src/eva02/plan.py
+++ b/src/eva02/plan.py
@@ -44,7 +44,7 @@
         self.w = {w: Wave(env, a["wave_" + w], k, w) for w in c.WAVES}
         self.gbcol = t("e_gbcol", [c.FFW, c.FFK, 2])
         self.gbrow = a["wave_a"].take("e_gbrow", [2, c.D])
-        self.gb = a["wave_a"].take("e_gb", [16, c.D])
+        self.gb = a["wave_b"].take("e_gb", [16, c.D])
         self.cols = Columns(env, a["main"], "e", 6, [(n, s("eva02_" + n), 128) for n in ("b_q", "b_k", "b_v")])
 class Wave:
     def __init__(self, env, zone, k, w):
~~~

The build should accept the larger wave_b use, the reads of e_gb in finish and rest should find their own bytes, and the check likely passes. A second fault behind the first, such as a wrong value in the last slot, is possible but was not seen.

~~~text
tile_stack_eva02_gmlpl_whispd_pythia410.py: 50 modules, 2845 lines
Relative error of output 0 in the simulator: 5.281e-03
Relative error of output 1 in the simulator: 6.379e-03
Relative error of output 2 in the simulator: 7.812e-03
Relative error of output 3 in the simulator: 8.293e-03
1 passed
~~~

## Why

The change makes rest in src/eva02/own.py seed its sums from p.gb, the tile e_gb. That tile lay in wave_a at offsets 31744 to 33792, inside p_qd, which takes the last 9216 bytes of the zone. In src/schedule.py, feed_forward receives pcache.clear, which sets p_qd to zero, and finish_rest comes later. The check stopped in seed_rows on a read of e_gb that conflicted with p_qd; the message does not name the caller, but in program order the read in rest is the one after the clear. With the take of e_gb moved to wave_b in src/eva02/plan.py as the one edit, the check passed. In these runs, e_gb under p_qd held while its reads came before the clear, failed once a read came after it, and held again in wave_b, away from p_qd.

Read before the verdict: src/schedule.py:28-107, src/common/constants.py:1-41, src/schedule.py:108-181, src/common/arena.py:1-42, src/eva02/plan.py:1-80, src/pythia410/plan.py:1-62, src/common/norm.py:1-61, src/whispd/steps.py:38-100.
